# Will this change to a Trainium2 kernel pass its check?

The kernel runs 3 model parts in a row (t5enc, olmod, granited) on the 8 cores of one Trainium2 chip. It is written with Tile and Bass and kept as a source tree under src/, which a build step joins into one file. The check builds it, runs it in the instruction-level simulator with the race detector on, and compares the outputs with a reference. The source before the change passes.

## The change

~~~diff
--- a/src/granited/config.py
+++ b/src/granited/config.py
@@ -8,7 +8,7 @@
 G = 4
 EPS = 1e-5
 KTW = 264
-LANES = {0: 6}
+LANES = {0: 5}
 PIECE = 1024
 O_BEHIND = (4, 0, 0)
 HOLDS = {8: 7, 14: 8, 31: 9, 37: 10, 46: 11, 53: 12, 67: 13, 74: 14, 84: 15, 91: 16, 105: 17, 113: 18}
--- a/src/olmod/attn.py
+++ b/src/olmod/attn.py
@@ -1,9 +1,9 @@
-from src.common.base import ALU, AXX, BF16, F32
-from src.common.evacuate import scaled, times, transposed
+from src.common.base import BF16, F32
+from src.common.evacuate import times, transposed
 from src.common.layout import blocks
 from src.common.matmul import accumulate, column_to_rows
-from src.common.softmax import exps, inverse
-from src.olmod.config import B, GP, HD, HL, NG, NJ, NJ1, NR, NT, PAIRS
+from src.common.softmax import exps, inverse, minus_max
+from src.olmod.config import B, GP, HD, HL, NG, NJ, NJ1, NR, NT, PAIRS, SCALE
 def keys_transpose(L, g):
     kt = L.kt[g] = L.kc[g][:].rearrange("p (j s) -> p j s", j=NJ)
     n, keys = 4 if g == NG - 1 else 8, blocks(L.kc[g], NJ, HD)
@@ -26,16 +26,10 @@
                 ps[32 * t : 32 * t + 32, :], L.qm[:, rnd, t, :], cols, start=False, stop=rnd == NR - 1
             )
 def softmax(L):
-    parts = [ps[:] for ps in L.ps_s[:4]] + [L.s_new[:]]
-    for k, part in enumerate(parts):
-        if k == 4:
-            scaled(L.nc, part, L.ps_s[4][:], L.r_rows[:, 1:2])
-        L.nc.vector.tensor_reduce(L.mx[:, k : k + 1], part, AXX, ALU.max)
-    L.nc.vector.tensor_reduce(L.shift[:], L.mx[:], AXX, ALU.max)
-    L.nc.vector.tensor_scalar(L.shift[:], L.shift[:], -1.0, L.scale[:], ALU.mult, ALU.mult)
-    for k, part in enumerate(parts):
+    minus_max(L.nc, L.shift[:], [ps[:] for ps in L.ps_s], SCALE, L.mx[:])
+    for k, ps in enumerate(L.ps_s):
         e = L.e[:, 512 * k : 512 * k + (512 if k < 4 else 128)]
-        exps(L.nc, e, part, L.shift[:], L.scale[:], L.sums[:, k : k + 1])
+        exps(L.nc, e, ps[:], L.shift[:], SCALE, L.sums[:, k : k + 1])
 def transpose_weights(L):
     perm = L.perm[:].rearrange("p s t i -> p (s t i)")
     for j0, j1 in ((0, 8), (8, NJ1)):
--- a/src/olmod/config.py
+++ b/src/olmod/config.py
@@ -24,8 +24,8 @@
 NEG = -(2.0**100)
 WARM_A, WARM_B, WARM_Z = 0, 0, 0
 LANES, PIECE = 5, KIB
-QKV_HOLDS, KEY_HOLDS = {}, {4: 2, 8: 3}
-GATE_UP_HOLDS, DOWN_HOLDS = {1: 5}, {}
+QKV_HOLDS, KEY_HOLDS = {}, {1: 2, 3: 3}
+GATE_UP_HOLDS, DOWN_HOLDS = {4: 5}, {}
 SPEC = {
     "w_q": (None, EVERY),
     "w_k": (None, EVERY),
--- a/src/olmod/consts.py
+++ b/src/olmod/consts.py
@@ -1,8 +1,8 @@
-from src.common.base import ALU, AXX, F32
+from src.common.base import ALU, F32
 from src.common.matmul import columns_of
 from src.common.rope import rotation, signed_sines
-from src.olmod.config import B, GP, HL, NEG, NL, NR, NT, SG
-from src.olmod.plan import minus_half, new_tiles, norm_tiles
+from src.olmod.config import B, GP, NEG, NL, NR, NT, SG
+from src.olmod.plan import minus_half, new_tiles
 def gains(L):
     ps = L.ps.tile([B, 2, NL], F32, "ps_gain")
     L.nc.tensor.matmul(
@@ -17,10 +17,6 @@
     L.nc.vector.tensor_copy(L.cols[:, 0:6], ps[:])
     L.gqk = L.cols[:, 2:6]
     rotation(L.nc, L.rot, L.const.ident_f[:], L.cols[:, 0:1], L.cols[:, 1:2], 64)
-def rows_of(L):
-    norm_tiles(L)
-    pairs = L.perm_f[:].rearrange("p s t i -> p (s t i)").rearrange("p (b h) -> p b h", h=HL)
-    L.nc.vector.tensor_reduce(L.row_of[:], pairs, AXX, ALU.add)
 def no_tokens(L):
     new_tiles(L)
     L.nc.gpsimd.memset(L.kt_new[:], 0.0)
--- a/src/olmod/plan.py
+++ b/src/olmod/plan.py
@@ -17,9 +17,9 @@
     land, out, last = (e.slots(GROUP, 2) for _ in range(3))
     b, d, f = b.slots(GROUP, 6), d.slots(GROUP, 10), f.slots(GROUP, 6)
     L.at_keys = [*last, *out, *land, *f]
-    L.at_values = [b[1], *q, *k, b[0], *last, *f[:4]]
+    L.at_values = [b[1], *d[:4], *q, *k, b[0], *last]
     L.at_out, L.at_new, L.at_landing, L.at_exps = out[0], new, land, f[4]
-    L.at_gate_up = [*L.at_values, *d[:4]]
+    L.at_gate_up = [*f[:4], *d[:4], *last, *b[:2], *q, *k]
     L.at_down = [d[4], d[6], out[0], f[5], new[0]]
     L.at_x1n, L.at_sg, L.at_z = d[8], b[4], b[5]
     L.kc, L.vc, L.kt, L.wg, L.wu = [], [], {}, [], []
@@ -42,13 +42,7 @@
     a = L.arena.tile
     L.v_new = a("v_new", [128, NG, HD], BF16, L.at_new[0])
     L.kt_new = a("kt_new", [128, NG, GP, SG], BF16, L.at_new[1])
-    L.s_new = a("s_new", [128, 128], F32, L.at_new[1] + bytes_of([NG, GP, SG], BF16))
-def norm_tiles(L):
-    z = L.arena.zone("a")
-    z.next = L.at_vn + NL * 2
-    L.mx, L.shift = z("mx", [5], F32), z("shift", [1], F32)
-    L.row_of, L.picked = z("row_of", [B], F32), z("picked", [2, B], F32)
-    L.r_rows, L.scale = z("r_rows", [2], F32), z("scale", [1], F32)
+    L.r_qk = a("r_qk", [128, 2, B], F32, L.at_new[1] + bytes_of([NG, GP, SG], BF16))
 def late(L):
     a = L.arena
     L.tp, L.ps = a.banks("olmod late transposes"), a.banks("olmod late")
@@ -82,8 +76,9 @@
     L.eps, L.r_a, L.ss_m = z("eps", [1], F32), z("r_a", [1], F32, B), z("ss_m", [1], F32, B)
 def softmax(L):
     a = L.arena
-    z, over = a.zone("f"), a.zone("f")
-    z.next, over.next = L.at_exps, L.at_exps
+    columns, z, over = a.zone("a"), a.zone("f"), a.zone("f")
+    columns.next, z.next, over.next = L.at_vn + NL * 2, L.at_exps, L.at_exps
+    L.mx, L.shift = columns("mx", [5], F32), columns("shift", [1], F32)
     L.sums = z("sums", [5], F32)
     L.e, L.et = z("e", [NJ1 * 128]), z("et", [NJ1, PAIRS])
     L.den, L.rden = z("den", [1], F32), z("rden", [PAIRS], F32)
--- a/src/olmod/qkv.py
+++ b/src/olmod/qkv.py
@@ -1,10 +1,10 @@
-from src.common.base import ALU, AXX, BF16, F32, N_CORES
+from src.common.base import BF16, F32, N_CORES
 from src.common.evacuate import times, transposed
 from src.common.exchange import ONE_ROW
 from src.common.layout import blocks, every
 from src.common.matmul import accumulate, side_by_side
 from src.common.norms import by_exp, row_sums, squares
-from src.olmod.config import B, D, DC, GP, HD, HL, NG, NL, NR, NT, SCALE, SG
+from src.olmod.config import B, D, DC, GP, HD, HL, NG, NL, NR, NT, SG
 def transpose_x(L):
     ps = L.tp.tile([128, 1024], BF16, "tp")
     bank = blocks(ps, DC, B), ps[:, : DC * B]
@@ -46,20 +46,18 @@
     nc.gpsimd.dma_start(out=L.v_dram[:, :], in_=L.vn[:])
     src = L.v_dram.rearrange("b n -> (b n)").rearrange("(g i e) -> i g e", g=NG, i=GP)
     nc.gpsimd.dma_start(out=L.v_new[0:128:SG, :, :], in_=src)
-def place_qk(L):
-    nc = L.nc
+def norm_qk(L):
+    ps_t = L.tp.tile([128, 2, B], F32, "ps_t")
+    row_sums(L.nc, ps_t[:].rearrange("p t b -> p (t b)"), L.const.ones_f[:N_CORES, :], [L.ss_all])
+    by_exp(L.nc, L.r_qk[:], ps_t[:], L.eps[:], D)
+def finish_qk(L):
+    nc, r = L.nc, L.r_qk
     L.qt = L.arena.tile("qt", [HD, B, HL], BF16, L.at_qt)
-    nc.vector.tensor_copy(L.qt[:], L.qk_rot[:, 0:HL, :].rearrange("p h b -> p b h"))
+    per_head = [r[:, t, :].unsqueeze(2).to_broadcast([128, B, HL]) for t in range(2)]
+    times(nc, L.qt[:], L.qk_rot[:, 0:HL, :].rearrange("p h b -> p b h"), per_head[0])
     q = L.qt[:].rearrange("p b h -> p (b h)").rearrange("p (s t i) -> p s t i", s=NR, t=NT)
     for s in range(NR):
         nc.vector.tensor_copy(L.qm[:, s, :, GP * s : GP * (s + 1)], q[:, s])
     new = L.kt_new[:].rearrange("p g i s -> p (g i) s")[:, :, 0].rearrange("p (b h) -> p b h", h=HL)
-    nc.vector.tensor_copy(new, L.qk_rot[:, HL : 2 * HL, :].rearrange("p h b -> p b h"))
-def norm_qk(L):
-    nc, ps_t = L.nc, L.tp.tile([128, 2, B], F32, "ps_t")
-    row_sums(nc, ps_t[:].rearrange("p t b -> p (t b)"), L.const.ones_f[:N_CORES, :], [L.ss_all])
-    times(nc, L.picked[:], ps_t[:], L.row_of[:].unsqueeze(1).to_broadcast([128, 2, B]))
-    nc.vector.tensor_reduce(L.r_rows[:], L.picked[:], AXX, ALU.add)
-    by_exp(nc, L.r_rows[:], L.r_rows[:], L.eps[:], D)
-    nc.vector.tensor_scalar(L.scale[:], L.r_rows[:, 0:1], SCALE, None, ALU.mult)
+    times(nc, new, L.qk_rot[:, HL : 2 * HL, :].rearrange("p h b -> p b h"), per_head[1])
 
--- a/src/olmod/steps.py
+++ b/src/olmod/steps.py
@@ -72,8 +72,7 @@
         "no_tokens": lambda: consts.no_tokens(L),
         "keys": lambda *groups: keys(L, *groups),
         "norm_qk": lambda: qkv.norm_qk(L),
-        "place_qk": lambda: qkv.place_qk(L),
-        "rows_of": lambda: consts.rows_of(L),
+        "place_qk": lambda: qkv.finish_qk(L),
         "scores": lambda: attn.scores(L),
         "softmax": lambda: attn.softmax(L),
         "weights": lambda: attn.transpose_weights(L),
--- a/src/schedule.py
+++ b/src/schedule.py
@@ -22,17 +22,18 @@
     F01 X2 F02 F03 X3 F04 O4 O5 X4 X5
 """
 FEED_FORWARD = """
-    sent olmod.allocate olmod.load_qkv olmod.load_keys:12 olmod.rows
-    L1 G:0,2 C:2,3 G:2,5 olmod.load_values:1 J0 D0 part:0,0 sent C:4,5 L2 L3 G:5,7 L4 L5 G:7,8 first_rows sent
-    part:0,1 J1 olmod.masks G:8,9 olmod.keys:0,1 J2 olmod.keys:2,3 G:9,11 J3 I0 olmod.x
-    olmod.turn_x olmod.keys:4 olmod.rotation olmod.queries olmod.keys:5 olmod.squares sent olmod.gain olmod.keys:6
-    J4 olmod.rotate olmod.new_values olmod.load_values:6 olmod.no_tokens olmod.place_values olmod.rows_of olmod.keys:7
-    J5 olmod.tables olmod.place_qk olmod.keys:8,9,10,11 olmod.scores olmod.norm_qk olmod.load_values:12 olmod.late
+    sent load_down olmod.allocate olmod.load_qkv olmod.load_keys:12 olmod.rows
+    L1 G:0,2 C:2,3 G:2,4 C:4,5 G:4,5 olmod.load_values:1 L2 L3 G:5,7 J0 D0 part:0,0 sent L4 L5 G:7,9 first_rows sent
+    part:0,1 J1 olmod.masks G:9,11 olmod.keys:0 J2 G:11,13 olmod.load_values:5 olmod.keys:1 J3 I0 olmod.x
+    olmod.turn_x olmod.keys:2 olmod.rotation olmod.queries olmod.keys:3 olmod.squares sent olmod.gain olmod.keys:4
+    J4 olmod.keys:5 olmod.new_values olmod.load_values:10 olmod.no_tokens olmod.place_values J5 olmod.keys:6
+    olmod.rotate olmod.tables olmod.keys:7,8 olmod.norm_qk olmod.keys:9 olmod.place_qk olmod.keys:10,11
+    olmod.scores olmod.load_values:12 olmod.late
 """
 OLMOD = """
-    load_output softmax t5enc.D:1,0,2 weights values:0,10 t5enc.Z0 t5enc.D:1,2,4 values:10,12
-    load_gate_up:12 mix t5enc.part:1 t5enc.G:11,15 load_gate_up:16 granited.allocate output t5enc.G:15,20 norm_y
-    t5enc.G:20,21 load_down:6 residual t5enc.G:21,25 residual_rows t5enc.Z1 hidden granited.load_early down t5enc.D2
+    load_output load_gate_up:4 softmax t5enc.D:1,0,2 weights values:0,10 t5enc.Z0 t5enc.D:1,2,4 values:10,12
+    load_gate_up:16 mix t5enc.part:1 t5enc.G:13,17 granited.allocate output t5enc.G:17,21 load_down:6 norm_y t5enc.G:21,22
+    residual t5enc.G:22,25 residual_rows t5enc.Z1 hidden granited.load_early down t5enc.D2
     granited.load_gate_up:0,3 granited.vectors granited.constants granited.keys:0,0,1,2 settle sum t5enc.part:2
     granited.own_gains granited.open_x
 """
--- a/src/t5enc/loads.py
+++ b/src/t5enc/loads.py
@@ -27,10 +27,13 @@
         L.w_o, ins["w_o"][:, :].rearrange("(r p j) n -> p r j n", p=P, j=2),
         L.w_o[:].rearrange("p (r j) n -> p r j n", j=2),
     )
-    w_d = by_tile(ins["w_down"])
-    down = [Load(L.w_d, w_d[:, j, :], L.w_d[:, j, :], piece=1024) for j in range(NF)]
-    first, second, last = ([hidden(L, n, m, name) for m, name in enumerate(("w_gate", "w_up"))] for n in range(3))
-    s.run("t5_ffn", [w_o, *first, *second, *down, *last])
+    s.run("t5_ffn", [
+        w_o,
+        *(hidden(L, n, m, name) for n in range(len(SLICES)) for m, name in enumerate(("w_gate", "w_up"))),
+    ])
+def down(L):
+    w = by_tile(L.ins["w_down"])
+    L.stream.run("t5_down", [Load(L.w_d, w[:, j, :], L.w_d[:, j, :], hold=1, lanes=5, piece=2048) for j in range(NF)])
 def hidden(L, n, m, name):
     lo, hi = SLICES[n]
     return Load(L.w_gu[n], by_tile(L.ins[name])[:, :, span(lo, hi - lo)], L.w_gu[n][:, m])
--- a/src/t5enc/steps.py
+++ b/src/t5enc/steps.py
@@ -98,6 +98,7 @@
     return {
         "F": lambda ij: up(*divmod(ij, 10)),
         "C": columns,
+        "load_down": lambda: loads.down(L),
         "sent": lambda: L.stream.payload_sent(),
         "L": lambda i: stats.ffn_row(L, i),
         "G": lambda n, m: ffn.ffn_unit(L, ORDER[n:m]),
~~~

## Review

No result has been printed yet, so nothing is known beyond the change itself. Which files make up src, so that the stream, the olmod plan and the schedule can be found and read?

~~~text
$ wc -l src/*
     1 src/NAME
   206 src/build.py
    57 src/common/arena.py
    14 src/common/base.py
    25 src/common/constants.py
    22 src/common/evacuate.py
    69 src/common/exchange.py
    10 src/common/handover.py
    16 src/common/kit.py
    16 src/common/layout.py
    36 src/common/matmul.py
    35 src/common/memory.py
    29 src/common/norms.py
    11 src/common/order.py
    19 src/common/rope.py
    13 src/common/routes.py
     9 src/common/script.py
    11 src/common/section.py
    21 src/common/softmax.py
    54 src/common/stream.py
    69 src/granited/attn.py
    26 src/granited/config.py
    30 src/granited/consts.py
    55 src/granited/loads.py
    41 src/granited/mlp.py
    71 src/granited/plan.py
    61 src/granited/qkv.py
    76 src/granited/residual.py
    67 src/granited/steps.py
    17 src/main.py
    63 src/olmod/attn.py
    43 src/olmod/config.py
    52 src/olmod/consts.py
    55 src/olmod/down.py
    68 src/olmod/loads.py
    20 src/olmod/mlp.py
    99 src/olmod/plan.py
    64 src/olmod/qkv.py
    56 src/olmod/residual.py
    26 src/olmod/rows.py
    92 src/olmod/steps.py
    74 src/schedule.py
    51 src/t5enc/attn.py
    31 src/t5enc/config.py
    48 src/t5enc/down.py
    60 src/t5enc/ffn.py
    39 src/t5enc/loads.py
   106 src/t5enc/plan.py
    63 src/t5enc/qkv.py
    26 src/t5enc/stats.py
   114 src/t5enc/steps.py
    41 src/t5enc/wo.py
  2478 total
~~~

The listing shows src/olmod/plan.py with 99 lines, where the changed offsets of tiles are set. Which bytes do at_values, at_gate_up and at_keys take, and who lies beside them?

~~~text
$ cat -n src/olmod/plan.py | sed -n '1,80p'
1	from src.common.base import BF16, F32, KIB, N_CORES, bytes_of
2	from src.common.exchange import Block
3	from src.common.memory import ALIGN
4	from src.olmod.config import (
5	    B, D, DC, FH, FL, GP, HC, HD, HL, NG, NJ1, NL, NR, NT, PAIRS, SG,
6	)
7	from src.olmod.rows import MINUS_HALF, ROW
8	W = 8 * KIB
9	GROUP = 4 * KIB
10	SENDS, DIAG = 512, 2560
11	def places(L):
12	    L.v_dram = L.nc.dram_tensor("v_new_rows", [B, NL], BF16)
13	    a, b, d, e, f = (L.arena.zone(z) for z in "abdef")
14	    L.at_w, L.at_rows = a.slots(W, 3), a.next
15	    q, k, new = ([at, at + GROUP] for at in L.at_w)
16	    e.next = e.hi - 6 * GROUP
17	    land, out, last = (e.slots(GROUP, 2) for _ in range(3))
18	    b, d, f = b.slots(GROUP, 6), d.slots(GROUP, 10), f.slots(GROUP, 6)
19	    L.at_keys = [*last, *out, *land, *f]
20	    L.at_values = [b[1], *q, *k, b[0], *last, *f[:4]]
21	    L.at_out, L.at_new, L.at_landing, L.at_exps = out[0], new, land, f[4]
22	    L.at_gate_up = [*L.at_values, *d[:4]]
23	    L.at_down = [d[4], d[6], out[0], f[5], new[0]]
24	    L.at_x1n, L.at_sg, L.at_z = d[8], b[4], b[5]
25	    L.kc, L.vc, L.kt, L.wg, L.wu = [], [], {}, [], []
26	def early(L):
27	    z = L.arena.zone("a")
28	    z.next = L.at_rows
29	    L.xn = z("xn", [D], parts=B)
30	    L.at_vn = z.next
31	    L.row_b, L.row_g = z("row_b", [6, 128], parts=1), z("row_g", [2, NL], parts=1)
32	    L.at_b = z.next
33	    L.rot = z("rot", [128], F32)
34	    L.xt = z("xt", [DC, B])
35	    L.sq = z("sq", [2 * HL, B])
36	    L.ss_mine = z("ss_mine", [2 * B], F32, parts=1)
37	    L.at_qt = z.next
38	    L.qkg, L.qk_rot = z("qkg", [2 * HL, B], F32), z("qk_rot", [2 * HL, B], F32)
39	    masks(L, L.arena.zone("h", SENDS))
40	    L.tp, L.ps = L.arena.banks("olmod transposes"), L.arena.banks("olmod projections")
41	def new_tiles(L):
42	    a = L.arena.tile
43	    L.v_new = a("v_new", [128, NG, HD], BF16, L.at_new[0])
44	    L.kt_new = a("kt_new", [128, NG, GP, SG], BF16, L.at_new[1])
45	    L.s_new = a("s_new", [128, 128], F32, L.at_new[1] + bytes_of([NG, GP, SG], BF16))
46	def norm_tiles(L):
47	    z = L.arena.zone("a")
48	    z.next = L.at_vn + NL * 2
49	    L.mx, L.shift = z("mx", [5], F32), z("shift", [1], F32)
50	    L.row_of, L.picked = z("row_of", [B], F32), z("picked", [2, B], F32)
51	    L.r_rows, L.scale = z("r_rows", [2], F32), z("scale", [1], F32)
52	def late(L):
53	    a = L.arena
54	    L.tp, L.ps = a.banks("olmod late transposes"), a.banks("olmod late")
55	    L.a_all, L.z_all = (a.tile(n, [B, N_CORES, NL], BF16, at) for n, at in zip(("a_all", "z_all"), L.at_landing))
56	    L.b_all = L.d_all = a.tile("b_all", [B, N_CORES, ROW], F32, L.at_b)
57	    L.landings = [t[:] for t in (L.a_all, L.b_all, L.z_all)]
58	    softmax(L)
59	    z = a.zone("a")
60	    z.next = L.at_new[1]
61	    L.mixt, L.ss_a = z("mixt", [HL, B]), z("ss_a", [1], F32, B)
62	    L.gains = z("gains", [2, NL], parts=B)
63	    L.junk = [z(f"junk{n}", [128], parts=B) for n in range(2)]
64	    at = z.next
65	    L.mt_all = z("mt_all", [DC, B])
66	    L.x1t = a.tile("x1t", [128, DC, B], BF16, at)
67	    sends = a.zone("h", SENDS)
68	    L.a_mine, L.b_mine, L.d_mine = (
69	        a.tile(n, [B, width], dtype, sends.take(-(-bytes_of([width], dtype) // ALIGN) * ALIGN))
70	        for n, width, dtype in (("a_mine", NL, BF16), ("b_mine", ROW, F32), ("d_mine", ROW, F32))
71	    )
72	    L.diag = a.tile("diag", [B, B], BF16, a.zones["h"][0] + DIAG)
73	    L.res = a.tile("res", [B, D], BF16, L.at_rows)
74	def block(L, others, n):
75	    return Block([*L.landings, *others], 4 + n)
76	def masks(L, z):
77	    L.mask_a = z("mask_a", [NT, GP])
78	    L.qm = z("qm", [NR, NT, 32])
79	    L.mask_b = z("mask_b", [5, GP, SG])
80	    L.perm_f, L.perm = z("perm_f", [NR, NT, GP], F32), z("perm", [NR, NT, GP])
~~~

The listing shows src/common/stream.py with 54 lines, probably the home of holds and lanes that the change sets. How do hold, lanes and piece order the loads, and who increments what a hold waits for?

~~~text
$ cat -n src/common/stream.py | sed -n '1,54p'
1	from contextlib import nullcontext
2	from typing import Any, NamedTuple
3	class Load(NamedTuple):
4	    tile: Any
5	    src: Any
6	    part: Any = None
7	    piece: int | None = None
8	    hold: int = 0
9	    lanes: int = 0
10	class Stream:
11	    LANES = 10
12	    def __init__(self, tc):
13	        self.tc, self.nc = tc, tc.nc
14	        self.ring = [tc.alloc_semaphore(f"lane{n}") for n in range(self.LANES)]
15	        self.lanes, self.lane = self.LANES, -1
16	        self.payloads = tc.alloc_semaphore("payloads")
17	        self.log = []
18	    def run(self, name, loads):
19	        count, done, moves = [0] * self.LANES, {}, []
20	        for load in loads:
21	            self.lanes = load.lanes or self.lanes
22	            lane = self.lane = (self.lane + 1) % self.lanes
23	            moves.append((load, self.ring[lane], count[lane]))
24	            count[lane] += 16
25	            done.setdefault((self.ring[lane], count[lane]), []).append(load.tile)
26	        with self.tc.tile_critical(name=name, done=done) as section:
27	            for load, sem, before in moves:
28	                self._start(load, sem, before)
29	        self.log.append(section.name)
30	    def _start(self, load, sem, before):
31	        sp = self.nc.sync
32	        if load.hold:
33	            sp.wait_ge(self.payloads, load.hold)
34	        if before:
35	            sp.wait_ge(sem, before)
36	        out = load.tile[:] if load.part is None else load.part
37	        kw = {} if load.piece is None else {"max_dma_last_dim": load.piece}
38	        sp.dma_start(out=out, in_=load.src, **kw).then_inc(sem, 16)
39	    def plain(self, *loads):
40	        for load in loads:
41	            kw = {} if load.piece is None else {"max_dma_last_dim": load.piece}
42	            self.log.append(self.nc.sync.dma_start(out=load.part, in_=load.src, **kw).ins.name)
43	    def payload_sent(self):
44	        self.nc.gpsimd.nop().then_inc(self.payloads, 1)
45	    def vectors(self, name, moves, scattered=None):
46	        nc, sem = self.nc, self.tc.alloc_semaphore(name)
47	        tiles = list({id(t): t for t, _, _ in moves}.values())
48	        short = nc.allow_non_contiguous_dma(reason=scattered) if scattered else nullcontext()
49	        with short, self.tc.tile_critical(name=name, done={(sem, 16 * len(moves)): tiles}) as section:
50	            for _, part, src in moves:
51	                nc.scalar.dma_start(out=part, in_=src).then_inc(sem, 16)
52	        self.log.append(section.name)
53	    def own(self, out, src):
54	        self.log.append(self.nc.gpsimd.dma_start(out=out, in_=src).ins.name)
~~~

Stream lanes persist between sections, and hold waits on payloads, incremented by a Pool nop. Hazards named: early load_down on old bytes, moved slots, hold counts met too early or blocking. Where do the loads and sent steps stand in the schedule?

~~~text
$ cat -n src/schedule.py | sed -n '1,74p'
1	from src.common.handover import keep_rows
2	from src.common.order import see_all
3	from src.common.script import Runner
4	from src.granited import steps as granited
5	from src.granited.config import B as GRANITED_ROWS
6	from src.olmod import steps as olmod
7	from src.olmod.config import B as OLMOD_ROWS
8	from src.t5enc import plan
9	from src.t5enc import steps as t5enc
10	START = """
11	    B6 T0 U0 B1 T1 U1 B1 K0 T2 R0 K1 E0 R1 U2 E1 T3 K2 R2 E2 U3 T4 K3 R3 U4 E3 T5 K4 R4 K5 E4 U5
12	    R5 E5 Q0 V0
13	"""
14	ATTENTION = """
15	    S0 Q2 S1 Q1 P0 V5 S2 V1 P1 V4 S3 V3 P2 S4 V2 P3 S5 A0 Q3 A1 N0 P4 M0 A2 P5 S6 Q4 S7 A3 N1
16	    Q5 P6 M1 S8 A4 Y0 P7 A5 S9 N2 O0 P8 A6 X0 S10 H1 A7 M2 N3 P9 S11 O1
17	"""
18	LAST_ATTENTION = """
19	    A8 M3 A9 N4 P10 Y3 P11 X1 M4 A10 A11 F00 N5 O2 O3 M5
20	"""
21	FIRST_HIDDEN = """
22	    F01 X2 F02 F03 X3 F04 O4 O5 X4 X5
23	"""
24	FEED_FORWARD = """
25	    sent olmod.allocate olmod.load_qkv olmod.load_keys:12 olmod.rows
26	    L1 G:0,2 C:2,3 G:2,5 olmod.load_values:1 J0 D0 part:0,0 sent C:4,5 L2 L3 G:5,7 L4 L5 G:7,8 first_rows sent
27	    part:0,1 J1 olmod.masks G:8,9 olmod.keys:0,1 J2 olmod.keys:2,3 G:9,11 J3 I0 olmod.x
28	    olmod.turn_x olmod.keys:4 olmod.rotation olmod.queries olmod.keys:5 olmod.squares sent olmod.gain olmod.keys:6
29	    J4 olmod.rotate olmod.new_values olmod.load_values:6 olmod.no_tokens olmod.place_values olmod.rows_of olmod.keys:7
30	    J5 olmod.tables olmod.place_qk olmod.keys:8,9,10,11 olmod.scores olmod.norm_qk olmod.load_values:12 olmod.late
31	"""
32	OLMOD = """
33	    load_output softmax t5enc.D:1,0,2 weights values:0,10 t5enc.Z0 t5enc.D:1,2,4 values:10,12
34	    load_gate_up:12 mix t5enc.part:1 t5enc.G:11,15 load_gate_up:16 granited.allocate output t5enc.G:15,20 norm_y
35	    t5enc.G:20,21 load_down:6 residual t5enc.G:21,25 residual_rows t5enc.Z1 hidden granited.load_early down t5enc.D2
36	    granited.load_gate_up:0,3 granited.vectors granited.constants granited.keys:0,0,1,2 settle sum t5enc.part:2
37	    granited.own_gains granited.open_x
38	"""
39	GRANITED = """
40	    load_gate_up:0,7 load:0 t5enc.D3 t5enc.part:3 keys:0,3 olmod.norm first_x rope
41	    olmod.result:0 project:0 olmod.result:1 x attend:0 t5enc.Z2 t5enc.D4 load_x out:0 t5enc.Z3 t5enc.D5 mlp:0
42	    load_gate_up:1,7 tables idle:10 down:0 load:1 next:1 keys:1,0,1,2,3 idle:4 project:1 heard t5enc.part:4 t5enc.part:5
43	    attend:1 idle:16 out:1 t5enc.Z4 idle:16
44	    mlp:1 t5enc.Z5 load_gate_up:2,7 tables idle:10 down:1 load:2 next:2 t5enc.rows keys:2,0,1,2,3 idle:4 project:2
45	    attend:2 t5enc.W0 t5enc.W1 t5enc.W2 t5enc.W3 t5enc.W4 t5enc.W5 idle:9 out:2 idle:9 mlp:2 idle:9 down:2
46	"""
47	def program(kit, t5, ol, gr):
48	    ex, arena = kit.ex, kit.arena
49	    run = Runner({
50	        "t5enc": t5enc.steps(t5),
51	        "olmod": olmod.steps(ol) | {"x": lambda: keep_rows(kit.nc, plan.out_rows(t5, OLMOD_ROWS), ol.xn[:])},
52	        "granited": granited.steps(gr) | {"x": lambda: granited.take_x(gr, ol.res[0:GRANITED_ROWS, :])},
53	    })
54	    t5enc.open_layer(t5)
55	    ol.ss_all, gr.before = plan.next_landing(t5, 2 * OLMOD_ROWS), ol
56	    olmod.open_layer(ol)
57	    run("t5enc", START)
58	    t5enc.late_constants(t5)
59	    with ex.block(plan.block(t5)):
60	        plan.attention_banks(t5)
61	        run("t5enc", ATTENTION)
62	        t5.ring = arena.banks("t5enc last attention")
63	        run("t5enc", LAST_ATTENTION)
64	        t5.ring = arena.banks("t5enc first hidden")
65	        run("t5enc", FIRST_HIDDEN)
66	        t5.ring, t5.down_ring, t5.sums_ring = (arena.banks(f"t5enc {n}") for n in ("ffn", "down", "sums"))
67	        run("t5enc", FEED_FORWARD)
68	    t5.ring, t5.down_ring = arena.banks("t5enc late"), arena.banks("t5enc last")
69	    with ex.block(olmod.block(ol, plan.late_landings(t5), 2)):
70	        run("olmod", OLMOD)
71	    with ex.block(granited.block(gr, plan.late_landings(t5), 4)):
72	        run("granited", GRANITED)
73	        see_all(kit.tc, kit.nc.sync, kit.stream.log, ex.log)
74	        run("granited", "finish")
~~~

In src/t5enc/plan.py, at which offsets lie w_d and w_gu, and which tiles lie in zone b?

~~~text
$ cat -n src/t5enc/plan.py | sed -n '1,80p'
1	from src.common.arena import cut
2	from src.common.base import BF16, F32, KIB, N_CORES, P
3	from src.common.exchange import Block
4	from src.t5enc.config import (
5	    DC, DH, HEADS, KT_D, N_HID, N_PB, N_PT, N_SN, N_XY, NEXT, NF, NT, SLICES, SSQ_GROUPS, STRIP, T, D,
6	)
7	MIX_O = 0
8	PART_O = 0
9	SEND_O = 8 * KIB
10	XYRAW_O = 16 * KIB
11	SUM_O = 19 * KIB
12	ROWS_O = 20 * KIB
13	SST_O = ROWS_O + NT * DC * 2
14	LAND = 24 * KIB
15	SN_O = 0
16	PB_O = SN_O + N_SN * T * 4
17	PT_O = PB_O + N_PB * T * 2
18	JUNK_O = PT_O
19	SCRATCH = PT_O + N_PT * T * 2
20	def allocate(L):
21	    a = L.arena
22	    L.all_rows = L.nc.dram_tensor("t5_rows", [T, D], BF16)[:, :]
23	    e, f = a.zone("e"), a.zone("f")
24	    L.land, L.scratch = e("land", [LAND // 2]), f("scratch", [SCRATCH // 2])
25	    L.at_k = e.next
26	    w_k, w_q, w_v = (e(name, [KT_D, DC]) for name in ("w_k", "w_q", "w_v"))
27	    L.w_qkv = [w_q, w_k, w_v]
28	    L.xt, L.xyraw = cut(L.land, 0, [KT_D, T]), cut(L.land, XYRAW_O, [2, T])
29	    L.junk = cut(L.scratch, JUNK_O, [D])
30	    x, xy = a.zone("b"), a.zone("b")
31	    L.x = [x(f"x{i}", [D]) for i in range(NT)]
32	    L.xy = [xy(f"xy{i}", [16 * P]) for i in range(NT)]
33	    weights, down = a.zone("d"), a.zone("c")
34	    L.w_gu = [weights(f"w_gu{lo}", [2, KT_D, (hi - lo) * P]) for lo, hi in SLICES]
35	    L.w_d = down("w_d", [NF, D])
36	    attention(L, a.zone("a"))
37	    strips, ffn = a.zone("g"), a.zone("g")
38	    L.bias = [strips(f"bias{h}", [STRIP]) for h in range(HEADS)]
39	    feed_forward(L, ffn, a.zone("h"))
40	def attention(L, z):
41	    L.w_o = z("w_o", [KT_D, DC])
42	    L.qt, L.kt = z("qt", [2, T]), z("kt", [2, T])
43	    L.rb = z("rb", [T], F32)
44	    L.xs, L.xres = z("xs", [NT, DC]), z("xres", [2, T])
45	    L.mixq = [z(f"mixq{n}", [DC]) for n in range(2)]
46	    L.mixt = [z(f"mixt{n}", [2 * P]) for n in range(2)]
47	    L.xyp = [z(f"xyp{n}", [2 * P]) for n in range(N_XY)]
48	    L.sq = [z(f"sq{n}", [2 * P]) for n in range(N_XY)]
49	    L.ssqcol = [z(f"ssqcol{n}", [32]) for n in range(2)]
50	    L.ssqrow = [z(f"ssqrow{n}", [32 * len(group)]) for n, group in enumerate(SSQ_GROUPS)]
51	    L.v = z("v", [NT, HEADS, DH + 1])
52	    L.flip = z("flip", [P])
53	    L.g_a, L.g_af, L.g_m = z("g_a", [KT_D]), z("g_af", [KT_D], F32), z("g_m", [2])
54	    L.ssx, L.rstd, L.split = z("ssx", [NT], F32), z("rstd", [NT], F32), z("split", [NT, 2])
55	    L.nmax = z("nmax", [2 * 2 * NT], F32)
56	    L.rinv = z("rinv", [NT, HEADS], F32)
57	    z.next = z.hi - 32
58	    L.mhalf = z("mhalf", [1], F32)
59	def feed_forward(L, z, sums):
60	    L.hid = [z(f"hid{n}", [NF * P]) for n in range(N_HID)]
61	    L.gu = [z(f"gu{n}", [2 * P]) for n in range(3)]
62	    L.gl = [z(f"gl{n}", [P]) for n in range(3)]
63	    L.rb2 = [z(f"rb2_{n}", [P], F32) for n in range(N_HID)]
64	    L.sst = cut(L.land, SST_O, [2, 8, 32])
65	    L.sum, L.mine0 = cut(L.land, SUM_O, [DC], F32), cut(L.land, SST_O, [DC])
66	    L.ssq = [sums(f"ssq_in{n}", [8 * 32 * len(group)]) for n, group in enumerate(SSQ_GROUPS)]
67	    L.ssq2, L.rstd2, L.split2 = sums("ssq2", [NT, 8], F32), sums("rstd2", [NT], F32), sums("split2", [NT, 2])
68	def attention_banks(L):
69	    a = L.arena
70	    L.pt_bank, (L.o_bank,), L.s = a.fixed("t5enc exps"), a.fixed("t5enc products"), a.fixed("t5enc scores", 1024)
71	    L.ring = a.banks("t5enc attention")
72	def block(L):
73	    L.mix01 = L.arena.tile("mix01", [P, 2 * 8 * 2 * P], BF16, L.at_k)
74	    free = [L.land[:, LAND // 2 - 16 :], L.mix01[:]]
75	    return Block([*free, *(t[:] for t in (*L.xy, *L.ssq))], 2 * NT + len(SSQ_GROUPS) + 4)
76	def next_landing(L, n):
77	    return cut(L.ssq[0], 0, [n], F32)[0:N_CORES]
78	def late_landings(L):
79	    return [L.land[:, XYRAW_O // 2 : XYRAW_O // 2 + 16], L.all_rows]
80	def mix_view(L, i):
~~~

The holds in olmod/config.py change, and their use has not been printed. In src/olmod/loads.py, which loads carry QKV_HOLDS, KEY_HOLDS and GATE_UP_HOLDS, and how many slots does each loader take?

~~~text
$ cat -n src/olmod/loads.py | sed -n '1,68p'
1	from itertools import islice
2	from src.common.base import BF16, KIB
3	from src.common.layout import by_block, by_partition, by_tile
4	from src.common.rope import angle_moves
5	from src.common.stream import Load
6	from src.olmod.config import D, DC, DOWN_HOLDS, FL, GATE_UP_HOLDS, GU, HD, HL, KEY_HOLDS, LANES, NG, NJ, NL, PIECE, QKV_HOLDS
7	def rows(L):
8	    ins, b, g = L.ins, L.row_b, L.row_g
9	    moves = angle_moves(b, ins, 64, 2)
10	    for k, name in ((2, "g_qn"), (4, "g_kn")):
11	        moves.append((b, b[:, k : k + 2, :], ins[name][:].rearrange("(o h e) -> o h e", o=1, h=HL)))
12	    moves += [(g, g[:, k, :], ins[name][:].unsqueeze(0)) for k, name in enumerate(("g_a2", "g_m2"))]
13	    L.stream.vectors("olmod_rows", moves)
14	def qkv(L):
15	    L.wqkv = [L.arena.tile(n, [128, DC * NL], BF16, at) for n, at in zip(("wq", "wk", "wv"), L.at_w)]
16	    srcs = (L.ins[n][:, :].rearrange("(p c) n -> p (c n)", p=128) for n in ("w_q", "w_k", "w_v"))
17	    L.stream.run("olmod_qkv", [
18	        Load(t, src, piece=PIECE, lanes=LANES, hold=QKV_HOLDS.get(n, 0)) for n, (t, src) in enumerate(zip(L.wqkv, srcs))
19	    ])
20	def groups(L, name):
21	    return L.ins[name].rearrange("b h s e -> (b h s e)").rearrange("(g p f) -> p g f", g=NG, p=128)
22	def cached(L, tiles, name, places, upto, holds, how):
23	    flat, loads = groups(L, name), []
24	    for n in range(len(tiles), upto):
25	        tiles.append(t := L.arena.tile(f"{name}{n}", [128, NJ * HD], BF16, places[n]))
26	        loads.append(Load(t, flat[:, n, :], hold=holds.get(n, 0), **how))
27	    L.stream.run(f"olmod_{name}{upto}", loads)
28	def keys(L, upto):
29	    cached(L, L.kc, "k_past", L.at_keys, upto, KEY_HOLDS, dict(lanes=LANES, piece=PIECE))
30	def values(L, upto):
31	    cached(L, L.vc, "v_past", L.at_values, upto, {}, dict(lanes=LANES, piece=PIECE))
32	def output(L):
33	    L.wo = L.arena.tile("wo", [128, DC, NL], BF16, L.at_out)
34	    L.stream.run("olmod_wo", [Load(L.wo, by_partition(L.ins["w_o"]), piece=PIECE)])
35	def gate_up(L, upto):
36	    loads = []
37	    for n in range(len(L.wg + L.wu) // GU, upto):
38	        k, m = divmod(n, 2)
39	        t = L.arena.tile(f"{'gu'[m]}{k}", [128, GU, FL], BF16, L.at_gate_up[n])
40	        (L.wg, L.wu)[m].extend(t[:, j, :] for j in range(GU))
41	        src = by_block(L.ins[("w_gate", "w_up")[m]], GU)[k]
42	        loads.append(Load(t, src, piece=PIECE, hold=GATE_UP_HOLDS.get(n, 0), lanes=LANES))
43	    L.stream.run(f"olmod_gate_up{upto}", loads)
44	def down_parts(L):
45	    pairs, tail = by_block(L.ins["w_down"], 2), by_tile(L.ins["w_down"])
46	    L.wd, L.wd_tiles, places = [[None] * 4 for _ in range(2)], [[], []], iter(L.at_down)
47	    def part(name, shape, half, at):
48	        L.wd_tiles[half].append(t := L.arena.tile(name, [128, *shape], BF16, at))
49	        return t
50	    for half, f0, src in ((0, 0, pairs[0]), (0, 2, pairs[1]), (1, 0, pairs[2]), (1, 2, tail[:, 6:7, :])):
51	        t = part(f"d{half}{f0}", src.shape[1:], half, next(places))
52	        for f in range(src.shape[1]):
53	            cols = t[:, f, :].rearrange("p (n q k) -> p n q k", n=2, q=2)
54	            L.wd[half][f0 + f] = [[cols[:, n, q, :] for q in range(2)] for n in range(2)]
55	        yield t, src, PIECE
56	    columns, at = tail[:, 7, :].rearrange("p (n q k) -> p n q k", n=2, q=2), next(places)
57	    L.wd[1][3] = [[], []]
58	    for q in range(2):
59	        t = part(f"d13{q}", [2, 512], 1, at + 2 * KIB * q)
60	        for n in range(2):
61	            L.wd[1][3][n].append(t[:, n, :])
62	        yield t, columns[:, :, q, :], None
63	def down(L, n):
64	    if not hasattr(L, "down_order"):
65	        L.down_order = enumerate(down_parts(L))
66	    L.stream.run("olmod_down", [
67	        Load(t, src, piece=piece, hold=DOWN_HOLDS.get(k, 0)) for k, (t, src, piece) in islice(L.down_order, n)
68	    ])
~~~

The slots of b, d, e and f now hold values and gate_up weights at new times, with 25 G units spread over both phases. In src/t5enc/ffn.py, which slice of w_gu and which hid tile does each unit of ORDER use, so that early values in d[:4] can be checked?

~~~text
$ cat -n src/t5enc/ffn.py | sed -n '1,60p'
1	from src.common.base import ACTF, P
2	from src.common.evacuate import times
3	from src.common.matmul import accumulate
4	from src.t5enc.config import KT_D, N_HID, NF
5	from src.t5enc.plan import weights_of, xy_view
6	N_BANKS = 3
7	def gate_and_up(L, i, j, bank):
8	    xy = xy_view(L, i)
9	    for half in range(2):
10	        pairs = [(weights_of(L, half, k, j), xy[:, k // 2, k % 2 * P : (k % 2 + 1) * P]) for k in range(KT_D)]
11	        last = accumulate(L.nc, bank[:, half * P : (half + 1) * P], pairs)
12	    return last
13	def scale(L, gu, bank, rb2):
14	    return times(
15	        L.nc,
16	        gu[:].rearrange("p (h t) -> p h t", h=2),
17	        bank[:, 0 : 2 * P].rearrange("p (h t) -> p h t", h=2),
18	        rb2[:].unsqueeze(1).broadcast_to([P, 2, P]),
19	    )
20	def gelu(L, g, gu):
21	    return L.nc.scalar.activation(out=g[:], in_=gu[:, 0:P], func=ACTF.Gelu_apprx_tanh)
22	def multiply(L, i, j, g, gu):
23	    return times(L.nc, L.hid[i % N_HID][:, j * P : (j + 1) * P], g[:], gu[:, P : 2 * P])
24	def ffn_up(L, i, j):
25	    bank = L.ring.bank()
26	    gate_and_up(L, i, j, bank)
27	    n = NF * i + j
28	    gu, g = L.gu[n % 3], L.gl[n % 3]
29	    def activate():
30	        scale(L, gu, bank, L.rb2[i % N_HID])
31	        gelu(L, g, gu)
32	    return activate, lambda: multiply(L, i, j, g, gu)
33	def ffn_unit(L, todo):
34	    nc, n, c = L.nc, len(todo), L.ffn_counters
35	    banks = [L.ring.bank() for _ in range(min(n, N_BANKS, len(L.ring.places)))]
36	    tiles, slices = {i for i, j in todo}, {j // 2 for i, j in todo}
37	    done = dict(
38	        pe=[*(L.w_gu[n] for n in sorted(slices)), *(L.xy[i] for i in sorted(tiles))],
39	        dve=[*banks, *(L.rb2[i % N_HID] for i in sorted(tiles))],
40	        act=[],
41	        mul=[*L.gu[:n], *L.gl[:n], *(L.hid[i % N_HID] for i in sorted(tiles))],
42	    )
43	    with c.section(**{name: {n: whole} for name, whole in done.items()}):
44	        for k, (i, j) in enumerate(todo):
45	            if k >= len(banks):
46	                c.wait(nc.tensor, "dve", k - len(banks) + 1)
47	            c.step(gate_and_up(L, i, j, banks[k % len(banks)]), "pe")
48	        for k in range(n + 1):
49	            if k < n:
50	                gu = L.gu[k % 3]
51	                if k >= 3:
52	                    c.wait(nc.vector, "mul", k - 2)
53	                c.wait(nc.vector, "pe", k + 1)
54	                c.step(scale(L, gu, banks[k % len(banks)], L.rb2[todo[k][0] % N_HID]), "dve")
55	                c.wait(nc.scalar, "dve", k + 1)
56	                c.step(gelu(L, L.gl[k % 3], gu), "act")
57	            if k > 0:
58	                c.wait(nc.vector, "act", k)
59	                m = k - 1
60	                c.step(multiply(L, *todo[m], L.gl[m % 3], L.gu[m % 3]), "mul")
~~~

The sizes of the ffn come from the config. In src/t5enc/config.py, what are ORDER, SLICES, N_HID, NF, D and KT_D, which fix the order of the units and the bytes of w_gu, w_d and hid?

~~~text
$ cat -n src/t5enc/config.py | sed -n '1,31p'
1	from src.common.base import EVERY, N_CORES, P
2	T, D, FF = 768, 2048, 5120
3	NT = T // P
4	HEADS, DH = 4, 64
5	DC = D // N_CORES
6	FC = FF // N_CORES
7	KT_D = D // P
8	HALF = KT_D // 2
9	NF = FC // P
10	RMS_EPS = 1e-6
11	NB = 2 * T - 1
12	STRIP = T + (NT - 1) * P
13	N_SN, N_PB, N_PT = 2, 4, 8
14	N_XY = 3
15	N_HID = 5
16	NEXT = 48
17	DVE_ONLY = (1,)
18	SLICES = ((0, 2), (2, 4), (4, 5))
19	ORDER = [(1, j) for j in range(NF)] + [(i, j) for j in range(NF) for i in range(2, NT)]
20	SSQ_GROUPS = ((0,), (1,), (2, 3), (4, 5))
21	SPEC = {
22	    "w_q": (None, EVERY),
23	    "w_k": (None, EVERY),
24	    "w_v": (None, EVERY),
25	    "pos_bias": (EVERY, None),
26	    "w_o": (None, EVERY),
27	    "g_m": (EVERY,),
28	    "w_gate": (None, EVERY),
29	    "w_up": (None, EVERY),
30	    "w_down": (EVERY, None),
31	}
~~~

J and D are probably in src/t5enc/down.py, still unread. Which tiles of w_d, hid and PSUM do the J steps and D steps read and write?

~~~text
$ cat -n src/t5enc/down.py | sed -n '1,48p'
1	from src.common.base import ALU, ENG, P
2	from src.common.evacuate import copier
3	from src.common.exchange import SLICES
4	from src.common.layout import span
5	from src.common.routes import on_rank0
6	from src.t5enc.config import D, DC, DVE_ONLY, N_HID, NEXT, NF
7	from src.t5enc.plan import out_rank0, out_slot, out_slots, out_view, part_out, part_view
8	WIDE = 512
9	def down(L, i, lo=0, hi=D // WIDE):
10	    for q in range(lo, hi):
11	        bank = (L.ring if i in DVE_ONLY else L.down_ring).bank()
12	        for j in range(NF):
13	            hid, w = L.hid[i % N_HID][:, span(j, 1)], L.w_d[:, j, span(q, 1, WIDE)]
14	            L.nc.tensor.matmul(bank[:], hid, w, start=j == 0, stop=j == NF - 1)
15	        out = part_out(L, i)[:, span(q, 1, WIDE // DC), :]
16	        copier(L.nc, 0 if i in DVE_ONLY else q + 1)(out, bank[:].rearrange("p (s c) -> p s c", c=DC))
17	def send(L, i, half=None):
18	    rows = {None: slice(0, P), 0: slice(0, NEXT), 1: slice(NEXT, P)}[half]
19	    src = part_out(L, i)[rows].rearrange("p s c -> p (s c)")
20	    L.ex.scatter(("part", i, half), part_view(L, i)[rows], src, SLICES)
21	def residual(L, i):
22	    bank = L.sums_ring.bank()
23	    for m in range(DC // P):
24	        L.nc.tensor.matmul(
25	            bank[:, span(m, 1)], L.xyraw[:, m, span(i, 1)], L.const.ident[:],
26	            start=m == 0, stop=m == 1, skip_group_check=True,
27	        )
28	    L.nc.scalar.copy(out_slot(L, i), bank[:, 0:DC])
29	def total(L, i, lo=0, hi=8):
30	    add(L, i, slice(0, P), lo, hi, out_slot(L, i))
31	def first_rows(L):
32	    rows = slice(0, NEXT)
33	    add(L, 0, rows, 0, 8, L.mine0[rows])
34	    L.ex.send(("out", 0), out_view(L), L.mine0[rows])
35	def add(L, i, rows, lo, hi, out):
36	    parts, x, y = part_view(L, i)[rows], out_slot(L, i)[rows], L.sum[rows]
37	    for r in range(lo, hi):
38	        L.nc.vector.tensor_tensor(out if r == 7 else y, y if r else x, parts[:, r, :], ALU.add)
39	def arrive_out(L):
40	    L.ex.arrive(("out", 0), [out_view(L)], hold=True)
41	def send_rows(L):
42	    dst = out_rank0(L)
43	    L.ex.to_rank0(("out", 1), lambda r: dst[r], out_slots(L), acquire=[L.all_rows])
44	def store_out(L, i, n=1):
45	    here = span(i, n)
46	    on_rank0(
47	        L.tc, ENG.SP, lambda: L.nc.sync.dma_start(out=L.out[here, :], in_=L.all_rows[here, :], max_dma_last_dim=512)
48	    )
~~~

The zone c holds w_d by plan.py lines 33 and 35 of t5enc, and other users of the zone are not yet known. Which lines of src take zones c, d, b, g and h or call payload_sent?

~~~text
$ grep -rnE 'zone\(|payload_sent|zones\[|\.sent\(|payloads' src
src/olmod/down.py:37:    L.stream.payload_sent()
src/olmod/down.py:55:    L.stream.payload_sent()
src/olmod/attn.py:63:    L.stream.payload_sent()
src/olmod/plan.py:13:    a, b, d, e, f = (L.arena.zone(z) for z in "abdef")
src/olmod/plan.py:27:    z = L.arena.zone("a")
src/olmod/plan.py:39:    masks(L, L.arena.zone("h", SENDS))
src/olmod/plan.py:47:    z = L.arena.zone("a")
src/olmod/plan.py:59:    z = a.zone("a")
src/olmod/plan.py:67:    sends = a.zone("h", SENDS)
src/olmod/plan.py:72:    L.diag = a.tile("diag", [B, B], BF16, a.zones["h"][0] + DIAG)
src/olmod/plan.py:85:    z, over = a.zone("f"), a.zone("f")
src/olmod/residual.py:24:    L.stream.payload_sent()
src/common/kit.py:9:        self.const = Constants(tc.nc, arena.zone("shared"))
src/common/arena.py:10:            self.zones[name] = (at, at + size)
src/common/arena.py:15:    def zone(self, name, skip=0):
src/common/arena.py:16:        lo, hi = self.zones[name]
src/common/stream.py:16:        self.payloads = tc.alloc_semaphore("payloads")
src/common/stream.py:33:            sp.wait_ge(self.payloads, load.hold)
src/common/stream.py:43:    def payload_sent(self):
src/common/stream.py:44:        self.nc.gpsimd.nop().then_inc(self.payloads, 1)
src/common/constants.py:6:        self.zeros = zone("zeros", [512])
src/common/constants.py:7:        self.ident, self.ident_f = zone("ident", [P]), zone("ident_f", [P], F32)
src/common/constants.py:8:        self.ones, self.ones_f = zone("ones", [P]), zone("ones_f", [P], F32)
src/granited/mlp.py:29:    L.stream.payload_sent()
src/granited/attn.py:65:    L.stream.payload_sent()
src/granited/plan.py:7:    a, b, c, d, e, f, g, h = (L.arena.zone(z) for z in "abcdefgh")
src/granited/plan.py:9:    d.next = L.arena.zones["d"][0] + 2 * SLOT
src/granited/residual.py:36:    L.stream.payload_sent()
src/t5enc/plan.py:23:    e, f = a.zone("e"), a.zone("f")
src/t5enc/plan.py:30:    x, xy = a.zone("b"), a.zone("b")
src/t5enc/plan.py:33:    weights, down = a.zone("d"), a.zone("c")
src/t5enc/plan.py:36:    attention(L, a.zone("a"))
src/t5enc/plan.py:37:    strips, ffn = a.zone("g"), a.zone("g")
src/t5enc/plan.py:39:    feed_forward(L, ffn, a.zone("h"))
src/t5enc/steps.py:101:        "sent": lambda: L.stream.payload_sent(),
~~~

ORDER puts j below 2 at indices 0, 1 and 5 to 12, so the d[:4] bytes end with G:11,13. Row 5 shares hid[0] with row 0. What do the letters J, D, I, C, L, part and Z run?

~~~text
$ cat -n src/t5enc/steps.py | sed -n '78,114p'
78	def feed_forward_steps(L):
79	    later = [lambda: None]
80	    def up(i, j):
81	        if j == 0:
82	            stats.ffn_columns(L, 0)
83	            stats.ffn_stats(L, 0)
84	        activate, gate = ffn.ffn_up(L, i, j)
85	        if j == 0:
86	            stats.ffn_row(L, 0)
87	        later.pop()()
88	        activate()
89	        later.append(gate)
90	        if j == 2:
91	            columns(1)
92	        if j == NF - 1:
93	            later.pop()()
94	    def columns(*tiles):
95	        for i in tiles:
96	            stats.ffn_columns(L, i)
97	        stats.ffn_stats(L, tiles[0], len(tiles))
98	    return {
99	        "F": lambda ij: up(*divmod(ij, 10)),
100	        "C": columns,
101	        "sent": lambda: L.stream.payload_sent(),
102	        "L": lambda i: stats.ffn_row(L, i),
103	        "G": lambda n, m: ffn.ffn_unit(L, ORDER[n:m]),
104	        "D": lambda i, *banks: down.down(L, i, *banks),
105	        "part": lambda i, *half: down.send(L, i, *half),
106	        "first_rows": lambda: down.first_rows(L),
107	        "J": lambda i: down.residual(L, i),
108	        "Z": lambda i, *part: down.total(L, i, *part),
109	        "I": lambda i: down.arrive_out(L),
110	        "rows": lambda: down.send_rows(L),
111	        "W": lambda i, *n: down.store_out(L, i, *n),
112	    }
113	def steps(L):
114	    return start_steps(L) | attention_steps(L) | feed_forward_steps(L)
~~~

D0 stands before G:7,9, the first unit of row 5 that writes hid[0]. The t5_down section has no earlier tile on its bytes, so it could stand early on SP and block on payload 1. Which lines of src use SP, fix the order, or set the scheduler?

~~~text
$ grep -rnE 'nc\.sync|ENG\.SP|engine=|schedul|priority|TileContext|in_order|see_all|nop\(|tile_pool|manual_dep|reuse_waits' src
src/main.py:5:from src.schedule import program
src/main.py:14:        tc.manual_schedule(),
src/schedule.py:2:from src.common.order import see_all
src/schedule.py:73:        see_all(kit.tc, kit.nc.sync, kit.stream.log, ex.log)
src/common/stream.py:31:        sp = self.nc.sync
src/common/stream.py:42:            self.log.append(self.nc.sync.dma_start(out=load.part, in_=load.src, **kw).ins.name)
src/common/stream.py:44:        self.nc.gpsimd.nop().then_inc(self.payloads, 1)
src/common/order.py:6:    tc.add_manual_dep(inst.ins, name, DATA, reason=reason)
src/common/order.py:7:def see_all(tc, engine, *groups):
src/common/order.py:8:    nop = engine.nop()
src/common/exchange.py:49:        self.nc.gpsimd.nop()
src/granited/loads.py:35:    L.in_order = ((l, *tile) for l in range(LAYERS) for tile in tiles(L, l))
src/granited/loads.py:39:        layer, key, ring, shape, moves = next(L.in_order)
src/t5enc/down.py:47:        L.tc, ENG.SP, lambda: L.nc.sync.dma_start(out=L.out[here, :], in_=L.all_rows[here, :], max_dma_last_dim=512)
~~~

The grep showed tc.manual_schedule() at main.py line 14, and SP uses in src only in stream.py, a see_all nop and the late store_out. Does the check on the changed kernel agree with the answer that no named hazard fires?

## Verdict

1. The change alters load order and slots, holds, lanes and the place of the q and k norm.
2. d[:4] is w_gu0: SLICES (0,2) give 2*16*256*2 = 16384 bytes, four 4096-byte slots. ORDER uses j below 2 at indices 0, 1 and 5 to 12. load_values:5 follows G:11,13, so Tile can order it. b[1] is xy1, last read at G:4,5, before load_values:1. load_down:6 follows G index 20, the last use of L.w_gu[1]. at_gate_up keeps the old set of bytes; load_gate_up:4, into f[:4], now stands ahead of softmax, and the other twelve loads stand behind values:10,12.
3. hid[0] and rb2[0] are shared by rows 0 and 5: D0 stands before G:7,9, which holds (5,0).
4. Holds: four sent steps remain before mix. Payload 1 precedes D0, and payload 3 precedes the first key use. Gate_up 4 waits for 5, sent at attn.py line 63, which needs no later load. manual_schedule likely keeps traced order, and outside stream.py the grep showed SP only in the see_all nop and the late store_out.
5. Weighing most: an SP block or early overwrite, closed by 2 and 4. Open: times in evacuate.py, scores and stats.py were not read; likely harmless.

Forecast: passes.

## The check

~~~text
tile_stack_t5enc_olmod_granited.py: 50 modules, 2310 lines
Relative error of output 0 in the simulator: 4.475e-03
Relative error of output 1 in the simulator: 6.726e-03
Relative error of output 2 in the simulator: 7.565e-03
1 passed
~~~

## What the pass rests on

The check passed, with relative errors of 4.475e-03, 6.726e-03 and 7.565e-03, so the answer held. The change runs D0 only after G:5,7, and ahead of the section G:7,9 that contains (5,0). With J0, D0, part:0,0 and their sent step moved just behind G:7,9, do the outputs still match the reference?

The order of D0 before G:7,9 guards the bytes of hid[0]. N_HID is 5, so row 0 and row 5 share that tile, and ORDER index 8 is (5, 0), whose product overwrites columns 0 to 127. With D0 behind G:7,9 it should multiply row 5's first block into row 0's sums, without a race or a deadlock, so that the first rows, and the later models fed from them, should be wrong.

~~~diff
--- a/src/schedule.py
+++ b/src/schedule.py
@@ -23,7 +23,7 @@
 """
 FEED_FORWARD = """
     sent load_down olmod.allocate olmod.load_qkv olmod.load_keys:12 olmod.rows
-    L1 G:0,2 C:2,3 G:2,4 C:4,5 G:4,5 olmod.load_values:1 L2 L3 G:5,7 J0 D0 part:0,0 sent L4 L5 G:7,9 first_rows sent
+    L1 G:0,2 C:2,3 G:2,4 C:4,5 G:4,5 olmod.load_values:1 L2 L3 G:5,7 L4 L5 G:7,9 J0 D0 part:0,0 sent first_rows sent
     part:0,1 J1 olmod.masks G:9,11 olmod.keys:0 J2 G:11,13 olmod.load_values:5 olmod.keys:1 J3 I0 olmod.x
     olmod.turn_x olmod.keys:2 olmod.rotation olmod.queries olmod.keys:3 olmod.squares sent olmod.gain olmod.keys:4
     J4 olmod.keys:5 olmod.new_values olmod.load_values:10 olmod.no_tokens olmod.place_values J5 olmod.keys:6
~~~

The build and the race detector should report nothing, and the check should fail on wrong values: output 0 likely exceeds its tolerance because row 0's down projection uses a block of row 5, and outputs 1 and 2 are likely wrong too.

~~~text
tile_stack_t5enc_olmod_granited.py: 50 modules, 2310 lines
Relative error of output 0 in the simulator: 1.349e-01
Relative error of output 1 in the simulator: 4.071e-01
Relative error of output 2 in the simulator: 4.292e-01
E   AssertionError: relative error 1.349230e-01 > 2e-2 in output 0
E   assert 0.13492296884521776 < 0.02
1 failed
~~~

## Why

In src/t5enc/ffn.py and src/t5enc/down.py, hid is indexed by i % N_HID, and N_HID is 5, so rows 0 and 5 share hid[0]. ORDER index 8 is (5, 0), whose product overwrites columns 0 to 127 of that tile. The changed src/schedule.py runs D0, which reads row 0 from hid[0], after G:5,7 and before G:7,9; it passed with errors of at most 7.565e-03. With J0, D0, part:0,0 and their sent step moved together behind G:7,9, output 0 failed with 1.349e-01, above 2e-2. The runs do not separate these four steps, nor isolate the moved slots, the holds, the lane counts or the new q and k norm. In these runs, the outputs matched where D0 stood before the G step containing (5, 0), and output 0 failed where it stood after.

Read before the verdict: src/olmod/plan.py:1-80, src/common/stream.py:1-54, src/schedule.py:1-74, src/t5enc/plan.py:1-80, src/olmod/loads.py:1-68, src/t5enc/ffn.py:1-60, src/t5enc/config.py:1-31, src/t5enc/down.py:1-48, src/t5enc/steps.py:78-114.
